# Will this change to a Trainium2 kernel pass its check?

The kernel runs 3 model parts in a row (loftr, citri, dsdec) on the 8 cores of one Trainium2 chip. It is written with Tile and Bass and kept as a source tree under src/, which a build step joins into one file. The check builds it, runs it in the instruction-level simulator with the race detector on, and compares the outputs with a reference. The source before the change passes.

## The change

~~~diff
--- a/src/citri/plan.py
+++ b/src/citri/plan.py
@@ -7,6 +7,6 @@
     "ident gb2 h3p hidp psend wup wdown wgate wupg wuk wukT lat0 lat1 lat2 latT "
 )
 DOWN = (
-    "ident y0o vc2 hid2 precv wdown yT ysum ysb wsq lat3 lat4 lat5 latT "
+    "ones5 ident y0o vc2 hid2 precv wdown yT ysum ysb wsq lat3 lat4 lat5 latT "
 )
 
--- a/src/common/arena.py
+++ b/src/common/arena.py
@@ -35,7 +35,7 @@
     ("qn", [128, 2, 48], BF), ("qr", [64, 2, 48], BF), ("qs", [128, 8, 10, 6], BF), ("qall", [128, 8, 10, 6], BF), ("qpad", [128, 5, 6, 32], BF),
     ("kvs", [48, 72], BF), ("kvall", [6, 8, 72], BF), ("latn", [6, 576], BF), ("lsq", [6, 4], F32), ("krt", [64, 6], BF),
     ("P", [96, 2, 513], BF), ("smx", [96, 2, 8], F32), ("PT", [128, 2, 4, 96], BF), ("pn", [96, 2, 6], BF), ("PTn", [6, 2, 96], BF), ("ctxT", [128, 4, 96], BF),
-    ("y2T", [128, 16, 48], BF), ("y2r", [48, 2048], BF), ("rotT", [64, 6, 513], BF),
+    ("y2T", [128, 16, 48], BF), *((f"y2r{q}", [48, 512], BF) for q in range(4)), ("rotT", [64, 6, 513], BF),
 ]
 PSEND = [("psend", [128, 8, 128], BF)]
 ACT3B = [
@@ -90,6 +90,7 @@
         for name, (offset, shape, dtype) in spots.items():
             setattr(self, name, nc.alloc_sbuf_tensor_at(name, shape, dtype, offset=offset))
         self.lat, self.wuv = [getattr(self, f"lat{b}") for b in range(6)], [getattr(self, f"wuv{b}") for b in range(4)]
+        self.y2r = [getattr(self, f"y2r{q}") for q in range(4)]
         self.bank = [nc.alloc_psum_tensor(f"bank{i}", [128, 512], F32) for i in range(BANKS)]
     def pick(self, names, banks):
         return [getattr(self, n)[:] for n in names.split()] + [self.bank[int(b)][:] for b in banks]
--- a/src/common/kernel.py
+++ b/src/common/kernel.py
@@ -7,7 +7,7 @@
 RING = 8
 SMALL = "gains taps citri dsdec edge x0 x1 loftr keys values issued latent"
 SECTIONS = "state dense pair down gate attend project mlp final"
-MARKS = "state gate kvs qs mixs os hid3 pair y0 rows0 y0r h3 parts rows1 y1"
+MARKS = "state gate kvs qs mixs os hid3 pair y0 rows0 y0r h3 parts rows1 y1 out0 out1 out2 out3"
 ROWS = "y0 y1 fs"
 class Kernel:
     def __init__(self, tc, ins, outs):
--- a/src/dsdec/final.py
+++ b/src/dsdec/final.py
@@ -14,14 +14,14 @@
     nc.vector.wait_ge(k.dve, n.dve)
     nc.vector.tensor_tensor(a.y2T[:, 0:2, :], a.fs[:].rearrange("p (i t) -> p i t", i=2), a.xn[:, 0:2, :], OP.add).then_inc(k.dve, 1)
     nc.vector.wait_ge(k.far.fs, arrivals(1))
-    for h, at in ((0, 2), (1, 8)):
-        end = 8 * h + 8
+    for q in range(4):
+        at, end = max(4 * q, 2), 4 * q + 4
         nc.vector.tensor_tensor(a.y2T[:, at:end, :], o[:, at:end, :], a.xn[:, at:end, :], OP.add).then_inc(k.dve, 1)
-    for h in range(2):
-        nc.tensor.wait_ge(k.dve, n.dve + h + 2)
-        transposes.turn(k, h, ((a.y2T[:, 8 * h + b, :], b * 128) for b in range(8))).then_inc(k.pe, 1)
-    for h, (engine, copy, sem) in enumerate(((nc.scalar, nc.scalar.copy, k.act), (nc.vector, nc.vector.tensor_copy, k.dve))):
-        engine.wait_ge(k.pe, n.pe + h + 1)
-        copy(a.y2r[:, h * 1024:h * 1024 + 1024], a.bf(h)[0:48, :]).then_inc(sem, 1)
-    return n._replace(pe=n.pe + 2, act=n.act + 1, dve=n.dve + 4)
+    for q in range(4):
+        nc.tensor.wait_ge(k.dve, n.dve + q + 2)
+        transposes.turn(k, q, ((a.y2T[:, 4 * q + b, :], b * 128) for b in range(4))).then_inc(k.pe, 1)
+        engine, copy = ((nc.scalar, nc.scalar.copy), (nc.vector, nc.vector.tensor_copy))[q % 2]
+        engine.wait_ge(k.pe, n.pe + q + 1)
+        copy(a.y2r[q][:], a.bf(q)[0:48, 0:512]).then_inc(getattr(k.mark, f"out{q}"), 1)
+    return n._replace(pe=n.pe + 4, dve=n.dve + 5)
 
--- a/src/dsdec/plan.py
+++ b/src/dsdec/plan.py
@@ -3,16 +3,16 @@
     "ident ones5 eps e2r sq sqb vc2 gl wex yT y0o y1T y1r x3f x3 x3q xg vc3 r3 r3c ones10 wq3 wkv qn qr turn wukT rot rotT wgate "
 )
 ATTEND = (
-    "ident eps qall qpad kvall latn lsq gc krt turn latT rotT P smx PT whose pn PTn lat0 lat1 lat2 lat3 lat4 lat5 ctxT wuv0 wuv1 wuv2 "
+    "ones5 ident eps qall qpad kvall latn lsq gc krt turn latT rotT P smx PT whose pn PTn lat0 lat1 lat2 lat3 lat4 lat5 ctxT wuv0 wuv1 wuv2 "
     "wuv3 wo3 wupg fall "
 )
 PROJECT = (
-    "wo3 mixall "
+    "ones5 wo3 mixall "
 )
 MLP = (
-    "oall x3 xn xnq vc3 xg2 ones11 eps r4 wgate wupg wdown3 gt ut tt "
+    "ones5 oall x3 xn xnq vc3 xg2 ones11 eps r4 wgate wupg wdown3 gt ut tt "
 )
 FINAL = (
-    "hidall wdown3 fall fs xn y2T y2r ident "
+    "ones5 hidall wdown3 fall fs xn y2T ident "
 )
 
--- a/src/schedule.py
+++ b/src/schedule.py
@@ -96,6 +96,7 @@
         n = down.own(k, n)
         n = gate.squeeze(k, n, k.mark.gate)
         n = cache.latents(k, n, 3, ((3, 4, 0), (5, 6, 0), (1, 2, 0)))
+        consts.warm(k, 7, 16)
         close(k, n, "down")
     return n
 def third(k, n):
@@ -105,7 +106,7 @@
         stream.run(k, plan3.WGATE, load3.third(k))
         n = gate.excite(k, n)
         n = o = out2.own(k, n)
-        consts.warm(k, 0, 16)
+        consts.warm(k, 0, 22)
         n = gate.forward(k, n)
         n = query3.norm(k, n)
         n = q = query3.project(k, n, k.mark.kvs)
@@ -145,6 +146,7 @@
             n = weights.turn(k, n, t, scaled[t])
         n = context.context(k, n)
         n = context.mix(k, n, k.mark.mixs)
+        consts.warm(k, 3, 24)
         close(k, n, "attend")
     return n
 def run(k):
@@ -164,27 +166,31 @@
     k.tc.no_sync_barrier()
     n = fourth(k, n)
     oproj3.gather_mix(k)
-    with section(k, "project", "4", plan3.PROJECT, ("os", 1, k.a.os[:])):
+    with section(k, "project", "34", plan3.PROJECT, ("os", 1, k.a.os[:])):
         n = oproj3.oproj(k, n, k.mark.os)
+        consts.warm(k, 3, 32)
         close(k, n, "project")
     oproj3.gather_o(k)
     stream.release(k)
-    with section(k, "mlp", "235", plan3.MLP, ("hid3", 1, k.a.hid3[:])):
+    with section(k, "mlp", "2356", plan3.MLP, ("hid3", 1, k.a.hid3[:])):
         stream.behind(k, 4)
         stream.run(k, plan3.WDOWN, load3.sixth(k))
         n = mlp3.norm(k, n)
         n = mlp3.gate(k, n, k.mark.hid3)
+        consts.warm(k, 6, 24)
         close(k, n, "mlp")
     with solo(k, "y1", k.y1[:, :], k.a.y1r[:]):
         rows.keep(k, out2.places(k, k.y1), k.own.y1)
         rows.landed(k, k.y1, k.far.y1, 2, (k.own.y1, 32), k.mark.y1)
     sent = mlp3.gather_hidden(k)
     rows.store(k, k.y1, k.outs[1], sent)
-    with section(k, "final", "014", plan3.FINAL):
+    with section(k, "final", "01234", plan3.FINAL, *((f"out{q}", 1, k.a.y2r[q][:]) for q in range(4))):
         n = d = down3.down(k, n)
         final.send(k, d)
         k.nc.gpsimd.wait_ge(k.sent.pair, 48)
+        consts.warm(k, 1, 30)
         n = final.total(k, n)
         close(k, n, "final")
-    k.nc.scalar.dma_start(out=k.outs[2][:, :], in_=k.a.y2r[:])
+    for q in range(4):
+        (k.nc.sync if q % 2 else k.nc.scalar).dma_start(out=k.outs[2][:, q * 512:q * 512 + 512], in_=k.a.y2r[q][:])
 
~~~

## Review

The diff adds calls of consts.warm in five sections, lengthens the one in gate, and lends ones5 to the five and further banks to project, mlp and final. Where is warm defined, which callers exist in src/, and where is ones5 placed and written?

~~~text
$ grep -rnE 'warm\(|ones5|y2r|def section|def close|def turn' src
src/citri/norm.py:11:    consts.warm(k, 2, 8)
src/citri/norm.py:15:    consts.warm(k, 6, 24)
src/citri/norm.py:20:    consts.warm(k, 6, 18)
src/citri/out.py:15:def turn(k, n, pool, dve):
src/schedule.py:23:        consts.warm(k, 3, 60)
src/schedule.py:38:        consts.warm(k, 3, 24)
src/schedule.py:108:        consts.warm(k, 0, 16)
src/schedule.py:189:    k.nc.scalar.dma_start(out=k.outs[2][:, :], in_=k.a.y2r[:])
src/common/arena.py:14:    ("ident", [128, 128], BF), ("ones5", [128, 128], BF), ("ones10", [128, 128], BF), ("ones11", [128, 128], BF),
src/common/arena.py:38:    ("y2T", [128, 16, 48], BF), ("y2r", [48, 2048], BF), ("rotT", [64, 6, 513], BF),
src/common/sections.py:2:def section(k, name, banks, names, *ready):
src/common/sections.py:7:def close(k, n, name):
src/common/consts.py:8:    for t, v in ((a.ones5[:], 1 / 512), (a.brow[:], 0.0), (a.e0[:], 0.0)):
src/common/consts.py:21:def warm(k, bank, count):
src/common/consts.py:23:        k.nc.tensor.matmul(k.a.f32(bank)[:, 0:128], k.a.ones5[:], k.a.ones5[:], start=True, stop=True)
src/common/consts.py:40:def turn(k, n, rows, count, bank, out):
src/common/transposes.py:1:def turn(k, bank, pieces):
src/loftr/norm.py:42:    consts.warm(k, 3, 12)
src/loftr/norm.py:44:    consts.warm(k, 3, 14)
src/loftr/mlp.py:14:    consts.warm(k, 1, 6)
src/loftr/mlp.py:17:    n = norms.mean(k, n, a.ones5[:], 7, NP, [a.x1b[:, b, :] for b in range(4)], a.mu1[:])
src/loftr/mlp.py:18:    consts.warm(k, 1, 16)
src/loftr/mlp.py:21:    n = norms.deviation(k, n, a.ones5[:], 0, NP, [(a.c1q[:, b, :], n.act - 1 + b // 2) for b in range(4)], a.eps[:, 0:1], a.rs2[:])
src/loftr/mlp.py:22:    consts.warm(k, 1, 16)
src/loftr/plan.py:3:    "ident ones5 ones10 ones11 e0 eps edge x vr1 vr1b brow vc1 xh st1 mv1 rs1 hT neg ek kk vv qT sn sd wk wv wq wo vr2 vr2b vc2 gl vr3 "
src/loftr/plan.py:7:    "ident e0 eps edge sall sn sd qT neg mixT x brow wo x1b ones5 mu1 c1 c1q rs2 h2 gb1 vc1 wmup hid1 wmdown y0c y0o "
src/loftr/out.py:3:def turn(k, n):
src/dsdec/final.py:25:        copy(a.y2r[:, h * 1024:h * 1024 + 1024], a.bf(h)[0:48, :]).then_inc(sem, 1)
src/dsdec/plan.py:3:    "ident ones5 eps e2r sq sqb vc2 gl wex yT y0o y1T y1r x3f x3 x3q xg vc3 r3 r3c ones10 wq3 wkv qn qr turn wukT rot rotT wgate "
src/dsdec/plan.py:16:    "hidall wdown3 fall fs xn y2T y2r ident "
src/dsdec/vectors.py:13:def turn(k, n):
src/dsdec/weights.py:15:def turn(k, n, t, dve):
~~~

The grep shows warm at src/common/consts.py:21, a matmul at line 23 that writes columns 0 to 127 of one bank with start=True, and ones5 at arena.py:14. Seen in src/schedule.py, which tiles, banks and calls surround the warms in down, gate and attend?

~~~text
$ cat -n src/schedule.py | sed -n '84,163p'
84	        n = cache.keys(k, n, 4)
85	        n = cache.latents(k, n, 0, ((5, 6, 0), (7, 4, 0), (5, 6, 2)))
86	        n = up.run(k, n, False)
87	        n = down.partial(k, n)
88	        close(k, n, "pair")
89	    k.tc.no_sync_barrier()
90	    pair.parts(k, n)
91	    with solo(k, "y0", k.y0[:, :], k.a.y0r[:]):
92	        rows.keep(k, out.places(k, k.y0), k.own.y0)
93	        rows.landed(k, k.y0, k.far.y0, 3, (k.own.y0, 48), k.mark.y0)
94	    rows.store(k, k.y0, k.outs[0])
95	    with section(k, "down", "01234567", plan2.DOWN, ("gate", 3, a.e2s[:])):
96	        n = down.own(k, n)
97	        n = gate.squeeze(k, n, k.mark.gate)
98	        n = cache.latents(k, n, 3, ((3, 4, 0), (5, 6, 0), (1, 2, 0)))
99	        close(k, n, "down")
100	    return n
101	def third(k, n):
102	    a = k.a
103	    with section(k, "gate", "01234567", plan3.GATE, ("kvs", 1, a.kvs[:]), ("qs", 2, a.qs[:])):
104	        stream.behind(k, 2)
105	        stream.run(k, plan3.WGATE, load3.third(k))
106	        n = gate.excite(k, n)
107	        n = o = out2.own(k, n)
108	        consts.warm(k, 0, 16)
109	        n = gate.forward(k, n)
110	        n = query3.norm(k, n)
111	        n = q = query3.project(k, n, k.mark.kvs)
112	        n = query3.absorb(k, n, k.mark.qs)
113	        for sem, value in ((k.act, q.act), (k.dve, q.dve), (k.mark.qs, 2)):
114	            k.nc.tensor.wait_ge(sem, value)
115	        n = d = out2.rest(k, n)
116	        n = cache.rotary(k, n, (7, 3, 4))
117	        n = out2.turn(k, n, o.pool, d.dve)
118	        close(k, n, "gate")
119	    return n
120	def fourth(k, n):
121	    with section(k, "attend", "01234567", plan3.ATTEND, ("mixs", 1, k.a.mixs[:])):
122	        stream.behind(k, 3)
123	        stream.run(k, plan3.WUV, load3.fourth(k))
124	        n = p = scores.pack(k, n)
125	        n = final.blank(k, n)
126	        k.nc.tensor.wait_ge(k.act, p.act)
127	        k.nc.tensor.wait_ge(k.dve, p.dve)
128	        n = a = scores.scores(k, n, 0, 1)
129	        n = b = scores.scores(k, n, 1, 1)
130	        n = latent.run(k, n)
131	        k.nc.tensor.wait_ge(k.dve, n.dve)
132	        n = c = scores.scores(k, n, 0, 0)
133	        n = d = scores.scores(k, n, 1, 0)
134	        shifted = []
135	        for t, counts in enumerate(((a.pe, c.pe), (b.pe, d.pe))):
136	            n = weights.shift(k, n, t, counts)
137	            shifted.append(n.dve)
138	        scaled = []
139	        for t in range(2):
140	            n = w = weights.powers(k, n, t, shifted[t])
141	            n = weights.divide(k, n, t, w.act)
142	            n = weights.new(k, n, t)
143	            scaled.append(n.dve)
144	        for t in range(2):
145	            n = weights.turn(k, n, t, scaled[t])
146	        n = context.context(k, n)
147	        n = context.mix(k, n, k.mark.mixs)
148	        close(k, n, "attend")
149	    return n
150	def run(k):
151	    n = first(k)
152	    state.gather(k)
153	    stream.release(k)
154	    n = second(k, n)
155	    n = half(k, n)
156	    gate.gather(k)
157	    stream.release(k)
158	    n = third(k, n)
159	    query3.scatter(k)
160	    stream.release(k)
161	    with solo(k, "rows1", k.y1[:, :], k.a.y1r[:]):
162	        rows.send(k, out2.places(k, k.y1), k.far.y1, k.sent.y1)
163	        k.nc.gpsimd.nop().then_inc(k.mark.rows1, 1)
~~~

The earlier grep named src/dsdec/final.py and src/common/transposes.py. Which banks do the dsdec functions write and read, and at which lines do waits on k.pe, k.act and k.dve stand there?

~~~text
$ grep -rnE 'f32\(|bf\(|bank|wait_ge' src/dsdec
src/dsdec/latent.py:7:    nc.scalar.wait_ge(k.act, n.act + 1)
src/dsdec/latent.py:9:    nc.scalar.wait_ge(k.act, n.act + 2)
src/dsdec/latent.py:11:    nc.vector.wait_ge(k.act, n.act + 3)
src/dsdec/latent.py:13:    nc.tensor.transpose(a.bf(0)[0:64, 24:30], kv[:, 512:576], a.ident[0:6, 0:6])
src/dsdec/latent.py:14:    nc.tensor.wait_ge(k.dve, n.dve + 1)
src/dsdec/latent.py:16:        ins = nc.tensor.transpose(a.bf(0)[:, c * 6:c * 6 + 6], a.latn[:, c * 128:c * 128 + 128], a.ident[0:6, 0:6])
src/dsdec/latent.py:18:    nc.vector.wait_ge(k.pe, n.pe + 1)
src/dsdec/latent.py:19:    nc.vector.tensor_copy(a.krt[:], a.bf(0)[0:64, 24:30]).then_inc(k.dve, 1)
src/dsdec/latent.py:20:    nc.tensor.wait_ge(k.dve, n.dve + 2)
src/dsdec/latent.py:21:    nc.tensor.matmul(a.f32(1)[0:64, 0:6], a.turn[:], a.krt[:], start=True, stop=True).then_inc(k.pe, 1)
src/dsdec/latent.py:22:    nc.vector.tensor_copy(a.latT[:, :, :, NEW], a.bf(0)[:, 0:24].rearrange("p (c b) -> p b c", c=4)).then_inc(k.dve, 1)
src/dsdec/latent.py:23:    nc.vector.wait_ge(k.pe, n.pe + 2)
src/dsdec/latent.py:24:    nc.vector.tensor_copy(a.rotT[:, :, NEW], a.f32(1)[0:64, 0:6]).then_inc(k.dve, 1)
src/dsdec/down.py:10:        ins = product(k, a.f32(4)[:, i * 48:i * 48 + 48], ((block(a.wdown3, 3 * r + o, i)[0:p], a.hidall[0:p, r, o * 48:o * 48 + 48]) for r, o, p in rows))
src/dsdec/down.py:12:    nc.vector.wait_ge(k.pe, n.pe + 1)
src/dsdec/down.py:13:    nc.vector.tensor_copy(a.fs[:], a.f32(4)[:, 0:96]).then_inc(k.dve, 1)
src/dsdec/query.py:8:    nc.scalar.wait_ge(k.dve, n.dve)
src/dsdec/query.py:10:    nc.vector.wait_ge(k.dve, n.dve)
src/dsdec/query.py:14:    nc.tensor.wait_ge(k.act, n.act + 1)
src/dsdec/query.py:15:    product(k, a.f32(2)[:, 0:48], ((a.ones10[:], a.x3q[:, b, :]) for b in range(8))).then_inc(k.pe, 1)
src/dsdec/query.py:16:    product(k, a.f32(3)[0:48, 0:1], ((a.x3q[:, b, :], a.ones10[:, 0:1]) for b in range(8))).then_inc(k.pe, 1)
src/dsdec/query.py:17:    for i, (out, src, m) in enumerate(((a.r3[:], a.f32(2)[:, 0:48], 128), (a.r3c[:], a.f32(3)[0:48, 0:1], 48))):
src/dsdec/query.py:18:        nc.scalar.wait_ge(k.pe, n.pe + i + 1)
src/dsdec/query.py:20:        nc.scalar.wait_ge(k.act, n.act + 2 * i + 2)
src/dsdec/query.py:25:    q, r, kv = a.f32(4)[:, 0:96], a.f32(5)[0:64, 0:96], a.f32(6)[0:48, 0:72]
src/dsdec/query.py:31:    nc.tensor.wait_ge(k.small.latent, 16)
src/dsdec/query.py:33:    nc.vector.wait_ge(k.act, n.act - 2)
src/dsdec/query.py:35:        nc.vector.wait_ge(k.pe, n.pe + i + 1)
src/dsdec/query.py:37:    nc.scalar.wait_ge(k.act, n.act)
src/dsdec/query.py:38:    nc.scalar.wait_ge(k.pe, n.pe + 3)
src/dsdec/query.py:43:    nc.tensor.wait_ge(k.dve, n.dve - 1)
src/dsdec/query.py:47:            ins = nc.tensor.matmul(a.f32(7)[:, at:at + 48], a.wukT[:, h, c * 128:c * 128 + 128], a.qn[:, h, :], start=True, stop=True)
src/dsdec/query.py:49:    nc.tensor.wait_ge(k.dve, n.dve)
src/dsdec/query.py:50:    nc.tensor.matmul(a.f32(0)[0:64, 0:96], a.turn[:], a.qr[:].rearrange("p h t -> p (h t)"), start=True, stop=True).then_inc(k.pe, 1)
src/dsdec/query.py:51:    nc.scalar.wait_ge(k.pe, n.pe + 1)
src/dsdec/query.py:53:    nc.scalar.copy(qs[:, 0:8], a.f32(7)[:, 0:384].rearrange("p (i s b) -> p i s b", i=8, s=8)).then_inc(mark, 1)
src/dsdec/query.py:54:    nc.vector.wait_ge(k.pe, n.pe + 2)
src/dsdec/query.py:55:    nc.vector.tensor_copy(qs[0:64, 8:10], a.f32(0)[0:64, 0:96].rearrange("p (i s b) -> p i s b", i=2, s=8)).then_inc(mark, 1)
src/dsdec/final.py:14:    nc.vector.wait_ge(k.dve, n.dve)
src/dsdec/final.py:16:    nc.vector.wait_ge(k.far.fs, arrivals(1))
(103 lines in all)
~~~

The store read k.a.y2r at line 189 before, and the grep showed final.py waits and down.py line 10 on bank 4; it was cut before dsdec/mlp.py and context. Hazards to close: warm overwriting bank 6 after mlp3.gate, bank 3 after context.mix and oproj, bank 7 after cache.latents, bank 1 before final.total, plus the split marks. Imported through schedule.py as mlp3, which banks does src/dsdec/mlp.py use and which copies read them?

~~~text
$ cat -n src/dsdec/mlp.py | sed -n '1,50p'
1	from src.common import exchange, stream
2	from src.common.gemm import block, product
3	from src.common.ops import AF, OP, spread
4	from src.dsdec.config import VEC
5	from src.dsdec.plan import WGATE, WUP
6	def norm(k, n):
7	    nc, a = k.nc, k.a
8	    o = a.oall[:].rearrange("p r (i t) -> p (r i) t", i=2)
9	    half = (slice(0, 8), slice(8, 16))
10	    for h in half:
11	        nc.vector.tensor_tensor(a.xn[:, h, :], a.x3[:], o[:, h, :], OP.add).then_inc(k.dve, 1)
12	    for i, h in enumerate(half):
13	        nc.scalar.wait_ge(k.dve, n.dve + i + 1)
14	        nc.scalar.activation(out=a.xnq[:, h, :], in_=a.xn[:, h, :], func=AF.Square).then_inc(k.act, 1)
15	        g = a.vc3[:, VEC["g_m"] + 8 * i:VEC["g_m"] + 8 * i + 8]
16	        nc.vector.wait_ge(k.dve, n.dve + i + 1)
17	        nc.vector.tensor_tensor(a.xg2[:, h, :], a.xn[:, h, :], spread(g, 2, 48), OP.mult).then_inc(k.dve, 1)
18	    product(k, a.f32(5)[:, 0:48], ((a.ones11[:], a.xnq[:, b, :], *[(k.act, n.act + b // 8 + 1)] * (b % 8 == 0)) for b in range(16))).then_inc(k.pe, 1)
19	    nc.scalar.wait_ge(k.pe, n.pe + 1)
20	    nc.scalar.activation(out=a.r4[:], in_=a.f32(5)[:, 0:48], func=AF.Ln, bias=a.eps[:, 1:2]).then_inc(k.act, 1)
21	    nc.scalar.wait_ge(k.act, n.act + 3)
22	    nc.scalar.activation(out=a.r4[:], in_=a.r4[:], func=AF.Exp, scale=-0.5).then_inc(k.act, 1)
23	    nc.scalar.preload_act_table_set("exp_and_others")
24	    return n._replace(pe=n.pe + 1, act=n.act + 4, dve=n.dve + 4)
25	def gate(k, n, mark):
26	    nc, a = k.nc, k.a
27	    for w, load, bank in ((a.wgate, WGATE, 2), (a.wupg, WUP, 3)):
28	        stream.wait(nc.tensor, k, load)
29	        for o in range(3):
30	            ins = product(k, a.f32(bank)[:, o * 48:o * 48 + 48], ((block(w, i, o), a.xg2[:, i, :], *[(k.dve, n.dve - 1 + i // 8)] * (i % 8 == 0)) for i in range(16)))
31	        ins.then_inc(k.pe, 1)
32	    nc.vector.wait_ge(k.act, n.act)
33	    for i, (out, bank) in enumerate(((a.gt, 2), (a.ut, 3))):
34	        nc.vector.wait_ge(k.pe, n.pe + i + 1)
35	        nc.vector.tensor_tensor(out[:], a.f32(bank)[:, 0:144].rearrange("p (o t) -> p o t", o=3), spread(a.r4[:], 1, 3), OP.mult).then_inc(k.dve, 1)
36	    nc.scalar.wait_ge(k.dve, n.dve + 1)
37	    nc.scalar.activation(out=a.tt[:], in_=a.gt[:], func=AF.Tanh, scale=0.5).then_inc(k.act, 1)
38	    nc.vector.wait_ge(k.act, n.act + 1)
39	    nc.vector.scalar_tensor_tensor(a.tt[:], a.tt[:], 1.0, a.gt[:], OP.add, OP.mult).then_inc(k.dve, 1)
40	    nc.vector.wait_ge(k.dve, n.dve + 3)
41	    nc.vector.scalar_tensor_tensor(a.hid3[:], a.tt[:], 0.5, a.ut[:], OP.mult, OP.mult).then_inc(mark, 1)
42	    return n._replace(pe=n.pe + 2, act=n.act + 1, dve=n.dve + 3)
43	def gather_hidden(k):
44	    return exchange.broadcast(k.tc, (k.a.hidall[:], k.a.hid3[:].rearrange("p o t -> p (o t)"), exchange.GATHER))
~~~

The lines showed that src/dsdec/mlp.py uses banks 5, 2 and 3 at lines 18 and 27, not bank 6, so warm at bank 6 overwrites no copy source there. The diff changes the arena list, where ones5 stood at line 14 and y2r at line 38. Where are both placed, is any other tile's memory above ones5 or y2r0 to y2r3, and how are sizes aligned?

~~~text
$ cat -n src/common/arena.py | sed -n '1,80p'
1	from src.common.ops import BF, F32
2	BASE, END = 16640, 229344
3	BANKS = 8
4	def lay(base, *items):
5	    out = {}
6	    for name, shape, dtype in items:
7	        size = 4 if dtype == F32 else 2
8	        for n in shape[1:]:
9	            size *= n
10	        out[name] = (base, shape, dtype)
11	        base += -(-size // 32) * 32
12	    return out, base
13	CONST = [
14	    ("ident", [128, 128], BF), ("ones5", [128, 128], BF), ("ones10", [128, 128], BF), ("ones11", [128, 128], BF),
15	    ("e0", [128, 182], BF), ("edge", [128, 4], F32), ("eps", [128, 2], F32), ("brow", [128, 4, 512], BF),
16	    ("vr1", [8, 128], BF), ("vr1b", [20, 128], BF), ("vc1", [128, 28], F32), ("vr2", [88, 128], BF), ("vr2b", [57, 128], BF), ("vc2", [128, 145], F32),
17	    ("vr3", [32, 128], BF), ("vc3", [128, 32], F32), ("turn", [64, 64], BF), ("gc", [6, 512], BF), ("whose", [96, 2, 6], BF), ("cs", [64, 2], F32), ("csb", [64, 2], BF),
18	]
19	ACT1 = [
20	    ("x", [128, 2, 512], BF), ("xh", [128, 2, 512], BF), ("st1", [128, 2, 6], F32), ("mv1", [128, 2, 2], F32), ("rs1", [128, 2], F32),
21	    ("hT", [128, 4, 182], BF), ("neg", [128, 2, 512], F32), ("ek", [128, 2, 512], BF), ("kk", [128, 2, 512], BF), ("vv", [128, 2, 4, 129], BF),
22	    ("ssend", [128, 4, 65], BF), ("sall", [128, 8, 260], BF), ("sn", [128, 4, 128], BF), ("sd", [128, 4, 128], BF),
23	    ("qT", [128, 4, 182], BF), ("mixT", [128, 4, 182], BF), ("x1b", [128, 4, 182], BF), ("c1", [128, 4, 182], BF), ("c1q", [128, 4, 182], BF),
24	    ("mu1", [128, 182], F32), ("rs2", [128, 182], F32), ("h2", [128, 4, 183], BF), ("gb1", [128, 8], F32), ("hid1", [128, 8, 182], BF),
25	]
26	KEEP = [("y0c", [128, 4, 182], BF), ("y0o", [128, 4, 160], BF), ("y0r", [128, 2, 512], BF)]
27	ACT2 = [
28	    ("ub", [128, 8, 128], BF), ("c2", [128, 8, 128], BF), ("c2q", [128, 8, 128], BF), ("mu2", [128, 128], F32), ("rs3", [128, 128], F32), ("h3", [128, 8, 129], BF), ("gb2", [128, 8], F32), ("h3p", [128, 8, 129], BF),
29	    ("hid2", [128, 8, 128], BF), ("hidp", [128, 8, 128], BF), ("precv", [128, 8, 128], BF), ("yT", [128, 8, 128], BF), ("ysum", [128, 8], F32), ("ysb", [128, 8], BF),
30	    ("e2s", [128, 73], BF), ("e2r", [128, 8, 73], BF), ("sq", [128, 4], F32), ("sqb", [128, 1], BF), ("gl", [128, 3, 8], F32),
31	    ("y1T", [128, 8, 128], BF), ("y1r", [128, 1024], BF),
32	]
33	ACT3 = [
34	    ("x3f", [128, 8, 48], F32), ("x3", [128, 8, 48], BF), ("x3q", [128, 8, 48], BF), ("xg", [128, 16, 48], BF), ("r3", [128, 48], F32), ("r3c", [48, 1], F32),
35	    ("qn", [128, 2, 48], BF), ("qr", [64, 2, 48], BF), ("qs", [128, 8, 10, 6], BF), ("qall", [128, 8, 10, 6], BF), ("qpad", [128, 5, 6, 32], BF),
36	    ("kvs", [48, 72], BF), ("kvall", [6, 8, 72], BF), ("latn", [6, 576], BF), ("lsq", [6, 4], F32), ("krt", [64, 6], BF),
37	    ("P", [96, 2, 513], BF), ("smx", [96, 2, 8], F32), ("PT", [128, 2, 4, 96], BF), ("pn", [96, 2, 6], BF), ("PTn", [6, 2, 96], BF), ("ctxT", [128, 4, 96], BF),
38	    ("y2T", [128, 16, 48], BF), ("y2r", [48, 2048], BF), ("rotT", [64, 6, 513], BF),
39	]
40	PSEND = [("psend", [128, 8, 128], BF)]
41	ACT3B = [
42	    ("mixs", [128, 16, 6], BF), ("mixall", [128, 8, 96], BF), ("os", [128, 2, 48], BF), ("oall", [128, 8, 96], BF),
43	    ("xn", [128, 16, 48], F32), ("xnq", [128, 16, 48], BF), ("xg2", [128, 16, 48], BF), ("r4", [128, 48], F32),
44	    ("gt", [128, 3, 48], F32), ("tt", [128, 3, 48], F32), ("ut", [128, 3, 48], F32), ("hid3", [128, 3, 48], BF), ("fs", [128, 96], BF),
45	]
46	W1 = [("wk", [128, 4, 512], BF), ("wv", [128, 4, 512], BF), ("wq", [128, 4, 512], BF), ("wo", [128, 4, 512], BF)]
47	W1B = [("wdown", [128, 8, 1024], BF)]
48	W1C = [("wo3", [128, 16, 256], BF), ("hidall", [128, 8, 144], BF), ("fall", [128, 8, 96], BF)]
49	W2 = [("wmup", [128, 4, 1024], BF), ("wmdown", [128, 8, 512], BF)]
50	W2B = [("wgate", [128, 16, 384], BF)]
51	W3 = [("wup", [128, 8, 1024], BF)]
52	W3B = [(f"wuv{b}", [128, 2048], BF) for b in range(4)]
53	W4 = [("wupg", [128, 16, 384], BF)]
54	DIAG = [("diag", [128, 8, 11, 128], BF)]
55	DIAGB = [("latT", [128, 6, 4, 513], BF)]
56	OWN = [("wq3", [128, 16, 384], BF), ("wsq", [128, 8, 128], BF), ("wex", [128, 1024], BF), *((f"lat{b}", [128, 4, 512], BF) for b in range(6)), ("rot", [128, 6, 4, 64], BF),
57	       ("wkv", [128, 16, 72], BF), ("wuk", [128, 4, 2, 128], BF), ("wukT", [128, 2, 512], BF)]
58	LATE = [("wdown3", [128, 24, 256], BF)]
59	def plan():
60	    spots, marks = {}, {}
61	    def put(mark, base, items, room=None):
62	        got, end = lay(base, *items)
63	        assert room is None or end <= base + room, (mark, end - base, room)
64	        spots.update(got)
65	        marks[mark] = end
66	        return end
67	    a = put("const", BASE, CONST)
68	    b = max(put("act1", a, ACT1), put("act3", a, ACT3))
69	    put("psend", a, PSEND)
70	    c = put("keep", b, KEEP)
71	    d = put("act2", c, ACT2)
72	    put("act3b", c, ACT3B, 12832)
73	    e = put("w1", d, W1)
74	    put("w1b", d, W1B, e - d)
75	    put("w1c", d, W1C, e - d)
76	    f = put("w2", e, W2)
77	    put("w2b", e, W2B, f - e)
78	    h = put("w3", f, W3)
79	    put("w3b", f, W3B, h - f)
80	    f = put("w4", h, W4)
~~~

The arena lines showed ones5 in CONST at line 14 and the list of y2r at line 38; four tiles of 512 columns take the 4 times 1024 bytes that 2048 columns of two bytes took, so rotT behind them does not move. The diff now passes four ready entries named out0 to out3 to section. What do section and close in src/common/sections.py order with them?

~~~text
$ cat -n src/common/sections.py | sed -n '1,60p'
1	CLOSERS = 4
2	def section(k, name, banks, names, *ready):
3	    done = {(getattr(k.fin, name), CLOSERS): k.a.pick(names, banks)} | {(getattr(k.mark, m), value): [tensor] for m, value, tensor in ready}
4	    return k.tc.tile_critical(name=name, done=done)
5	def solo(k, mark, *tensors):
6	    return k.tc.tile_critical(name=mark, done={(getattr(k.mark, mark), 1): list(tensors)})
7	def close(k, n, name):
8	    for engine, sem, count in ((k.nc.tensor, k.pe, n.pe), (k.nc.scalar, k.act, n.act), (k.nc.vector, k.dve, n.dve), (k.nc.gpsimd, k.pool, n.pool)):
9	        engine.wait_ge(sem, count)
10	        engine.nop().then_inc(getattr(k.fin, name), 1)
~~~

The lines showed that section releases the named tiles and banks at four counts of fin, one nop per engine in close, and each ready tile at its mark; close waits for n.pe, n.act, n.dve and n.pool. The final hunk returns other counts and drops the act increment. Which increments and waits does the whole of src/dsdec/final.py hold, and do they match those counts?

~~~text
$ cat -n src/dsdec/final.py | sed -n '1,27p'
1	from src.common.ops import OP
2	from src.common import transposes
3	from src.common.cores import arrivals
4	from src.common.rows import to_rank0
5	def blank(k, n):
6	    k.nc.gpsimd.memset(k.a.fall[:], 0.0).then_inc(k.pool, 1)
7	    return n._replace(pool=n.pool + 1)
8	def send(k, n):
9	    places = [[(k.a.fall[:, r, :], k.a.fs[:])] for r in range(8)]
10	    to_rank0(k, places, ((k.dve, n.dve),), k.far.fs, k.sent.fs, ((k.sent.y0, 3), (k.sent.y1, 2), (k.sent.fs, 1)))
11	def total(k, n):
12	    nc, a = k.nc, k.a
13	    o = a.fall[:].rearrange("p r (i t) -> p (r i) t", i=2)
14	    nc.vector.wait_ge(k.dve, n.dve)
15	    nc.vector.tensor_tensor(a.y2T[:, 0:2, :], a.fs[:].rearrange("p (i t) -> p i t", i=2), a.xn[:, 0:2, :], OP.add).then_inc(k.dve, 1)
16	    nc.vector.wait_ge(k.far.fs, arrivals(1))
17	    for h, at in ((0, 2), (1, 8)):
18	        end = 8 * h + 8
19	        nc.vector.tensor_tensor(a.y2T[:, at:end, :], o[:, at:end, :], a.xn[:, at:end, :], OP.add).then_inc(k.dve, 1)
20	    for h in range(2):
21	        nc.tensor.wait_ge(k.dve, n.dve + h + 2)
22	        transposes.turn(k, h, ((a.y2T[:, 8 * h + b, :], b * 128) for b in range(8))).then_inc(k.pe, 1)
23	    for h, (engine, copy, sem) in enumerate(((nc.scalar, nc.scalar.copy, k.act), (nc.vector, nc.vector.tensor_copy, k.dve))):
24	        engine.wait_ge(k.pe, n.pe + h + 1)
25	        copy(a.y2r[:, h * 1024:h * 1024 + 1024], a.bf(h)[0:48, :]).then_inc(sem, 1)
26	    return n._replace(pe=n.pe + 2, act=n.act + 1, dve=n.dve + 4)
~~~

The printed lines match the counts: dve grows by one plus four, pe by four, and turn q waits for n.dve plus q plus two, after its own add. Warm at bank 1 stands ahead of the bank 1 transposes on the tensor engine. Open are bank 3 after context.mix and oproj and bank 7 after down. Reached through schedule.py, which lines name bank 3 or 7, or a bank by variable, in src/dsdec?

~~~text
$ grep -rnE '(context|oproj|weights|gate|down|cache|scores)[a-z0-9_]*\.py:|(f32|bf)\(([37]|[a-z][^)]*|[^0-9)][^)]*)\)' src/dsdec
src/dsdec/query.py:16:    product(k, a.f32(3)[0:48, 0:1], ((a.x3q[:, b, :], a.ones10[:, 0:1]) for b in range(8))).then_inc(k.pe, 1)
src/dsdec/query.py:17:    for i, (out, src, m) in enumerate(((a.r3[:], a.f32(2)[:, 0:48], 128), (a.r3c[:], a.f32(3)[0:48, 0:1], 48))):
src/dsdec/query.py:47:            ins = nc.tensor.matmul(a.f32(7)[:, at:at + 48], a.wukT[:, h, c * 128:c * 128 + 128], a.qn[:, h, :], start=True, stop=True)
src/dsdec/query.py:53:    nc.scalar.copy(qs[:, 0:8], a.f32(7)[:, 0:384].rearrange("p (i s b) -> p i s b", i=8, s=8)).then_inc(mark, 1)
src/dsdec/final.py:25:        copy(a.y2r[:, h * 1024:h * 1024 + 1024], a.bf(h)[0:48, :]).then_inc(sem, 1)
src/dsdec/mlp.py:30:            ins = product(k, a.f32(bank)[:, o * 48:o * 48 + 48], ((block(w, i, o), a.xg2[:, i, :], *[(k.dve, n.dve - 1 + i // 8)] * (i % 8 == 0)) for i in range(16)))
src/dsdec/mlp.py:35:        nc.vector.tensor_tensor(out[:], a.f32(bank)[:, 0:144].rearrange("p (o t) -> p o t", o=3), spread(a.r4[:], 1, 3), OP.mult).then_inc(k.dve, 1)
src/dsdec/cache.py:9:    nc.vector.tensor_copy(a.wukT[:].rearrange("p h c -> p (h c)"), a.bf(bank)).then_inc(k.dve, 1)
src/dsdec/cache.py:16:            bank = a.bf(pair[h])
src/dsdec/cache.py:33:        bank = a.bf(banks[i])
src/dsdec/scores.py:9:    return [k.a.f32(BANKS[t][s])[0:96, 0:SPANS[s][1]] for s in (1, 0)]
src/dsdec/scores.py:17:            ins = nc.tensor.matmul(a.f32(BANKS[t][s])[32 * i:32 * i + 32, 0:m], a.qpad[0:p, c, b, :], keys, start=c == 0, stop=c == 4)
src/dsdec/context.py:10:            bank = a.f32(c // 2)
src/dsdec/context.py:21:        copy(a.ctxT[:, 2 * h:2 * h + 2, :].rearrange("p c n -> p (c n)"), a.f32(h)[:, 0:192]).then_inc(sem, 1)
~~~

The grep showed context.py using bank c divided by 2 and copying from bank h, and scores.py using BANKS by variable; it did not show what context.mix uses. The diff puts warm at bank 3 just after mix, with mix ending in the mark mixs. Which bank does mix in src/dsdec/context.py write, and what has the tensor engine waited for before it?

~~~text
$ cat -n src/dsdec/context.py | sed -n '1,50p'
1	from src.common import stream
2	from src.common.gemm import product
3	from src.dsdec.plan import WUV
4	def context(k, n):
5	    nc, a = k.nc, k.a
6	    for t in range(2):
7	        nc.tensor.wait_ge(k.dve if t else k.act, n.dve if t else n.act)
8	        for c in range(4):
9	            cols, at = slice(c * 128, c * 128 + 128), (c % 2) * 96 + t * 48
10	            bank = a.f32(c // 2)
11	            rows = a.PTn[:, t, :].rearrange("b (i h) -> b i h", i=3)[:, :, 0:16]
12	            nc.tensor.matmul(bank[:, at:at + 48], a.latn[:, cols], rows, start=t == 0 and c % 2 == 0, stop=False, skip_group_check=True)
13	            for i in range(3):
14	                for j in range(4):
15	                    ins = nc.tensor.matmul(bank[:, at + 16 * i:at + 16 * i + 16], a.lat[3 * t + i][:, j, cols], a.PT[:, t, j, 32 * i:32 * i + 16],
16	                                           start=False, stop=j == 3, skip_group_check=True)
17	            if t and c % 2:
18	                ins.then_inc(k.pe, 1)
19	    for h, (engine, copy, sem) in enumerate(((nc.scalar, nc.scalar.copy, k.act), (nc.vector, nc.vector.tensor_copy, k.dve))):
20	        engine.wait_ge(k.pe, n.pe + h + 1)
21	        copy(a.ctxT[:, 2 * h:2 * h + 2, :].rearrange("p c n -> p (c n)"), a.f32(h)[:, 0:192]).then_inc(sem, 1)
22	    return n._replace(pe=n.pe + 2, act=n.act + 1, dve=n.dve + 1)
23	def mix(k, n, mark):
24	    nc, a = k.nc, k.a
25	    for b in range(4):
26	        stream.wait(nc.tensor, k, WUV + b)
27	    nc.tensor.wait_ge(k.act, n.act)
28	    nc.tensor.wait_ge(k.dve, n.dve)
29	    for h in range(16):
30	        ins = product(k, a.f32(2)[:, h * 6:h * 6 + 6], ((a.wuv[c][:, h * 128:h * 128 + 128], a.ctxT[:, c, h:96:16]) for c in range(4)))
31	    ins.then_inc(k.pe, 1)
32	    nc.vector.wait_ge(k.pe, n.pe + 1)
33	    nc.vector.tensor_copy(a.mixs[:].rearrange("p h b -> p (h b)"), a.f32(2)[:, 0:96]).then_inc(mark, 1)
34	    return n._replace(pe=n.pe + 1)
~~~

Mix writes and reads bank 2, not bank 3, and ahead of its matmuls the tensor engine waits for act and dve at context.py lines 27 and 28. Bank 3 with 4 in project, bank 7 in down, and the allocation of the four new marks remain open. In all of src/, where do banks 4 and 7 appear by number, and where are marks made?

~~~text
$ grep -rnE '(f32|bf)\([47]\)|def (oproj|squeeze|own)\(|MARKS|alloc_sem|semaphore|, 7\)|bank=|banks\[|pair\[' src
src/citri/down.py:19:def own(k, n):
src/citri/gate.py:6:def squeeze(k, n, mark):
src/citri/conv.py:4:BANKS = (0, 1, 7)
src/citri/conv.py:30:        if b in (2, 5, 7):
src/citri/out.py:2:def own(k, n):
src/common/kernel.py:10:MARKS = "state gate kvs qs mixs os hid3 pair y0 rows0 y0r h3 parts rows1 y1"
src/common/kernel.py:15:            return SimpleNamespace(**{n: tc.alloc_semaphore(f"{kind}_{n}", **options) for n in names.split()})
src/common/kernel.py:18:        self.pe, self.act, self.dve, self.pool = (tc.alloc_semaphore(f"at_{n}") for n in Counts._fields)
src/common/kernel.py:19:        self.ring = [tc.alloc_semaphore(f"ring{i}") for i in range(RING)]
src/common/kernel.py:20:        self.go = tc.alloc_semaphore("go")
src/common/kernel.py:21:        self.small, self.fin, self.mark = sems("small", SMALL), sems("fin", SECTIONS), sems("mark", MARKS)
src/loftr/kv.py:4:KEYS, VALUES = (2, 3), (6, 7)
src/dsdec/down.py:10:        ins = product(k, a.f32(4)[:, i * 48:i * 48 + 48], ((block(a.wdown3, 3 * r + o, i)[0:p], a.hidall[0:p, r, o * 48:o * 48 + 48]) for r, o, p in rows))
src/dsdec/down.py:13:    nc.vector.tensor_copy(a.fs[:], a.f32(4)[:, 0:96]).then_inc(k.dve, 1)
src/dsdec/query.py:25:    q, r, kv = a.f32(4)[:, 0:96], a.f32(5)[0:64, 0:96], a.f32(6)[0:48, 0:72]
src/dsdec/query.py:47:            ins = nc.tensor.matmul(a.f32(7)[:, at:at + 48], a.wukT[:, h, c * 128:c * 128 + 128], a.qn[:, h, :], start=True, stop=True)
src/dsdec/query.py:53:    nc.scalar.copy(qs[:, 0:8], a.f32(7)[:, 0:384].rearrange("p (i s b) -> p i s b", i=8, s=8)).then_inc(mark, 1)
src/dsdec/cache.py:16:            bank = a.bf(pair[h])
src/dsdec/cache.py:21:            transposes.turn(k, pair[h], ((a.lat[b][:, j, cols[c]], c * 512 + j * 128) for c in range(2) for j in range(4))).then_inc(k.pe, 1)
src/dsdec/cache.py:33:        bank = a.bf(banks[i])
src/dsdec/cache.py:34:        transposes.turn(k, banks[i], ((a.rot[:, 2 * i + b, j, :], b * 512 + j * 128) for b in range(2) for j in range(4))).then_inc(k.pe, 1)
src/dsdec/scores.py:2:BANKS = ((4, 5), (6, 7))
src/dsdec/oproj.py:6:def oproj(k, n, mark):
src/dsdec/oproj.py:10:        ins = product(k, a.f32(4)[:, i * 48:i * 48 + 48], ((block(a.wo3, h, i), a.mixall[:, :, h * 6:h * 6 + 6]) for h in range(16)))
src/dsdec/oproj.py:13:    nc.vector.tensor_copy(a.os[:].rearrange("p i t -> p (i t)"), a.f32(4)[:, 0:96]).then_inc(mark, 1)
~~~

The grep showed oproj writing and reading bank 4 at oproj.py lines 10 and 13, so warm at bank 3 in project touches neither, and it showed cache.py using banks by variable, which schedule.py line 98 gives as 1 to 6 for latents in down. It did not show the bank of down.own. In src/citri/down.py, does own use bank 7, and what waits stand before its end?

~~~text
$ cat -n src/citri/down.py | sed -n '1,50p'
1	from src.citri.config import VEC
2	from src.citri.pair import HALF
3	from src.citri.plan import WDOWN
4	from src.common import stream
5	from src.common.gemm import block, product
6	from src.common.ops import OP
7	def partial(k, n):
8	    nc, a = k.nc, k.a
9	    nc.tensor.wait_ge(k.dve, n.dve)
10	    stream.wait(nc.tensor, k, WDOWN)
11	    for o in range(8):
12	        out = a.f32(4 + o % 4)[:, 0:128]
13	        if o >= 4:
14	            nc.tensor.wait_ge(k.act, n.act + o - 3)
15	        product(k, out, ((block(a.wdown, i, o), a.hidp[:, i, :], *[(k.act, n.act - 7 + i)] * (o == 0)) for i in range(8))).then_inc(k.pe, 1)
16	        nc.scalar.wait_ge(k.pe, n.pe + o + 1)
17	        nc.scalar.copy(a.psend[:, o, :], out).then_inc(k.act, 1)
18	    return n._replace(pe=n.pe + 8, act=n.act + 8)
19	def own(k, n):
20	    nc, a = k.nc, k.a
21	    for o in range(8):
22	        out = a.f32(o)[:, 0:128]
23	        product(k, out, ((block(a.wdown, i, o), a.hid2[:, i, :]) for i in range(8))).then_inc(k.pe, 1)
24	    nc.vector.wait_ge(k.pair.parts, HALF)
25	    for o in range(8):
26	        nc.vector.wait_ge(k.pe, n.pe + o + 1)
27	        bias = a.vc2[:, VEC["b_down"] + o:VEC["b_down"] + o + 1]
28	        nc.vector.scalar_tensor_tensor(a.yT[:, o, :], a.f32(o)[:, 0:128], bias, a.precv[:, o, :], OP.add, OP.add, accum_out=a.ysum[:, o:o + 1]).then_inc(k.dve, 1)
29	    return n._replace(pe=n.pe + 8, dve=n.dve + 8)
~~~

own does use bank 7: the vector engine reads it at src/citri/down.py line 28 for o equal to 7, as the last of eight dve increments, and own holds no tensor wait on that read. Squeeze runs next, before the warm at bank 7. In src/citri/gate.py, does squeeze make the tensor engine wait for a vector count behind those eight reads?

~~~text
$ cat -n src/citri/gate.py | sed -n '1,40p'
1	from src.citri.config import NEXT, VEC
2	from src.citri.plan import WEX, WSQ
3	from src.common import exchange, stream
4	from src.common.ops import AF, AX, OP, spread
5	from src.common.gemm import product
6	def squeeze(k, n, mark):
7	    nc, a = k.nc, k.a
8	    nc.gpsimd.wait_ge(k.pool, n.pool)
9	    nc.gpsimd.tensor_copy(a.e2s[:, 48:72].rearrange("p (b c) -> p b c", b=4), a.y0o[:, :, NEXT]).then_inc(mark, 1)
10	    nc.gpsimd.wait_ge(k.dve, n.dve)
11	    nc.gpsimd.tensor_copy(a.e2s[:, 0:48].rearrange("p (b c) -> p b c", b=8), a.yT[:, :, NEXT]).then_inc(mark, 1)
12	    nc.vector.wait_ge(k.dve, n.dve)
13	    nc.vector.tensor_copy(a.ysb[:], a.ysum[:]).then_inc(k.dve, 1)
14	    stream.wait(nc.tensor, k, WSQ)
15	    nc.tensor.wait_ge(k.dve, n.dve + 1)
16	    out = a.f32(0)[:, 0:1]
17	    product(k, out, ((a.wsq[:, i, :], a.ysb[:, i:i + 1]) for i in range(8))).then_inc(k.pe, 1)
18	    nc.vector.wait_ge(k.pe, n.pe + 1)
19	    nc.vector.tensor_copy(a.e2s[:, 72:73], out).then_inc(mark, 1)
20	    return n._replace(pe=n.pe + 1, dve=n.dve + 1)
21	def gather(k):
22	    exchange.broadcast(k.tc, (k.a.e2r[:], k.a.e2s[:], exchange.GATHER))
23	def excite(k, n):
24	    nc, a = k.nc, k.a
25	    nc.vector.tensor_reduce(a.sq[:, 0:1], a.e2r[:, :, 72], AX.X, OP.add).then_inc(k.dve, 1)
26	    nc.scalar.wait_ge(k.dve, n.dve + 1)
27	    nc.scalar.activation(out=a.sqb[:], in_=a.sq[:, 0:1], func=AF.Relu, scale=1 / 1024, bias=a.vc2[:, VEC["b_sq"]:VEC["b_sq"] + 1]).then_inc(k.act, 1)
28	    stream.wait(nc.tensor, k, WEX)
29	    nc.tensor.wait_ge(k.act, n.act + 1)
30	    for o in range(8):
31	        ins = nc.tensor.matmul(a.f32(1)[:, o:o + 1], a.wex[:, o * 128:o * 128 + 128], a.sqb[:], start=True, stop=True)
32	    ins.then_inc(k.pe, 1)
33	    nc.vector.wait_ge(k.pe, n.pe + 1)
34	    nc.vector.tensor_tensor(a.gl[:, 1, :], a.f32(1)[:, 0:8], a.vc2[:, VEC["b_ex"]:VEC["b_ex"] + 8], OP.add).then_inc(k.dve, 1)
35	    nc.scalar.wait_ge(k.dve, n.dve + 2)
36	    nc.scalar.activation(out=a.gl[:, 1, :], in_=a.gl[:, 1, :], func=AF.Tanh, scale=0.5).then_inc(k.act, 1)
37	    nc.scalar.preload_act_table_set("natural_log_exp_and_others")
38	    nc.vector.wait_ge(k.act, n.act + 2)
39	    nc.vector.scalar_tensor_tensor(a.gl[:, 2, :], a.gl[:, 1, :], 1.0, a.gl[:, 0, :], OP.add, OP.mult).then_inc(k.dve, 1)
40	    return n._replace(pe=n.pe + 1, act=n.act + 2, dve=n.dve + 3)
~~~

squeeze answers the bank 7 question: the tensor engine waits at src/citri/gate.py line 15 for the count that follows all eight vector reads of own, so warm at bank 7 comes after them. The lines read show no hazard that fires. Semaphore limits, the handling of five done entries and the final DMA waits stay unread. What does the check report?

## Verdict

1. The change adds warm matmuls, which write columns 0 to 127 of a bank (consts.py:23), and splits y2r into four tiles with marks out0 to out3.
2. Down, bank 7: own's last vector read is citri/down.py:28. gate.py:15 makes the tensor engine wait for n.dve plus 1, behind all eight reads. schedule.py:98 gives latents banks 1 to 6. Closed.
3. Attend, bank 3: context.py:27-28 wait for act and dve before mix, and mix uses bank 2. Closed. Project: oproj uses bank 4 (oproj.py:10, 13), and the section now holds bank 3. Closed.
4. Mlp, bank 6: mlp.py:18 and 27 use banks 5, 2 and 3. Closed. Final, bank 1: warm precedes the transposes on the tensor engine, and down3 uses bank 4 (dsdec/down.py:10). Gate only lengthens a warm already at bank 0.
5. Memory: four times 1024 bytes equals the old 4096, so rotT stays in place (arena.py:38).
6. Counts: dve rises by 1 plus 4, pe by 4; turn q waits for n.dve plus q plus 2. Each mark has one increment, and sections.py:3 releases its own y2r tile at 1. close no longer waits for the copies, but the stores depend on the marks.
7. Open: semaphore capacity, several done entries and Tile's wait of the stores on sync and scalar were not read; likely harmless. The bank overwrites weigh most, and the lines close them.

Forecast: passes.

## The check

~~~text
tile_stack_loftr_citri_dsdec.py: 49 modules, 1559 lines
Relative error of output 0 in the simulator: 2.718e-03
Relative error of output 1 in the simulator: 3.253e-03
Relative error of output 2 in the simulator: 4.538e-03
1 passed
~~~

## What the pass rests on

The run passed, with output 2 at a relative error of 4.538e-03, so the run reported neither a race nor a deadlock. The choice of bank 6 for the warm in mlp looks decisive: no wait on the vector engine stands between the matmuls of gate and that warm. What does the check report when the warm takes bank 3 instead?

The warm of section mlp follows gate in src/dsdec/mlp.py with no tensor wait on the vector engine. Bank 6 keeps it away from banks 2 and 3, which the vector engine reads at line 35 after its waits for k.pe at line 34. With bank 3 the warm writes columns 0 to 127, which overlap the columns 0 to 143 that the read for a.ut takes. Nothing then orders that read with the warm, so the race detector should stop the run with a data race on bank 3.

~~~diff
--- a/src/schedule.py
+++ b/src/schedule.py
@@ -177,7 +177,7 @@
         stream.run(k, plan3.WDOWN, load3.sixth(k))
         n = mlp3.norm(k, n)
         n = mlp3.gate(k, n, k.mark.hid3)
-        consts.warm(k, 6, 24)
+        consts.warm(k, 3, 24)
         close(k, n, "mlp")
     with solo(k, "y1", k.y1[:, :], k.a.y1r[:]):
         rows.keep(k, out2.places(k, k.y1), k.own.y1)
~~~

The build should succeed, and the simulator's race detector likely raises RaceCondition between a tensor-engine matmul write to bank 3 at src/common/consts.py line 23 and the vector read at src/dsdec/mlp.py line 35.

~~~text
tile_stack_loftr_citri_dsdec.py: 49 modules, 1559 lines
E   concourse._compat.FailWithoutRetryException: tile_critical(done=...) section critical_4650_mlp (traced at src/schedule.py:175): no instruction of the body reads or writes bank6: name an access that no operand shows in a keepalive_nop (read) or clobber_nop (write) before it
1 failed
~~~

## Why

In the changed section `mlp`, norm uses bank 5 and gate uses banks 2 and 3 (src/dsdec/mlp.py), and the new warm is what touches the added bank 6; this version passed. With the warm moved to bank 3 and the list left at 2356, the build refused the section because no instruction of its body reads or writes bank6. The runs do not isolate the bank overwrites or the waits that the verdict cites.

The try slipped in changing the warm's bank but not the section's list: it stopped at the build, so the forecast race on bank 3 stayed untested.

In these runs, `mlp` was refused when its list named a bank that its body did not touch, and held with 2, 3 and 5 before the change and 2, 3, 5 and 6 after it, each used in the body.

Read before the verdict: src/schedule.py:84-163, src/dsdec/mlp.py:1-50, src/common/arena.py:1-80, src/common/sections.py:1-60, src/dsdec/final.py:1-27, src/dsdec/context.py:1-50, src/citri/down.py:1-50, src/citri/gate.py:1-40.
